# Will this change to a Trainium2 kernel pass its check?

The kernel runs 4 model parts in a row (lintf, samvit, mingru, tinystar) on the 8 cores of one Trainium2 chip. It is written with Tile and Bass and kept as a source tree under src/, which a build step joins into one file. The check builds it, runs it in the instruction-level simulator with the race detector on, and compares the outputs with a reference. The source before the change passes.

## The change

~~~diff
--- a/src/common/elu.py
+++ b/src/common/elu.py
@@ -1,7 +1,7 @@
 from src.common.isa import ALU, FN
-def elu1(p, out, bank, low, grown, mark):
+def elu1(p, out, bank, low, grown, mark, free=None):
     v, half = bank.ap, bank.ap.shape[-1] // 2
-    m = p.act.after(mark).activation(low, v, FN.Relu, scale=-1.0)
+    m = p.act.after(mark, free).activation(low, v, FN.Relu, scale=-1.0)
     for h in (slice(0, half), slice(half, 2 * half)):
         g = p.act.after(m).activation(grown[:, h], low[:, h], FN.Exp, scale=-1.0)
         out_mark = p.dve.after(g).scalar_tensor_tensor(out[:, h], v[:, h], 0.0, grown[:, h], ALU.max, ALU.add)
--- a/src/lintf/attend.py
+++ b/src/lintf/attend.py
@@ -44,5 +44,6 @@
 def stage(p):
     spin(p, 6, 5, p.ident_ready)
     hT = norm(p)
-    return share(p, keys_values(p, hT))
+    kv = keys_values(p, hT)
+    return kv[0], share(p, kv)
 
--- a/src/lintf/mix.py
+++ b/src/lintf/mix.py
@@ -2,31 +2,30 @@
 from src.common.isa import ALU
 from src.common.mm import bias_col, bias_row, chain, cols_by, rows_by
 from src.common.turn import bf16, turn
-from src.common.warm import spin
 from src.lintf import config as C
 ALL = slice(0, 512)
 RESIDUAL = 7
-def queries(p):
+def queries(p, k):
     t, bank = p.t, p.bank[5]
     for j in range(4):
         s = slice(j * 128, j * 128 + 128)
         steps = cols_by(t("l.hT"), t("l.wq"), s) + [bias_col(p, t("l.rows"), C.ROW_Q, s, 128)]
-        m = chain(p, bank.ap[:, s], steps)
-    return elu1(p, t("l.qT").rearrange("p j r -> p (j r)"), bank, t("l.low"), t("l.exp"), m)
+        m = chain(p, bank.ap[:, s], steps, p.stream.mark("l.wq"))
+    return elu1(p, t("l.qT").rearrange("p j r -> p (j r)"), bank, t("l.low"), t("l.exp"), m, k)
 def residual(p):
     t = p.t
-    return chain(p, p.bank[RESIDUAL].ap, [(t("ident"), t("l.x")), bias_row(p, t("l.rows"), C.ROW_O, ALL, 128)], part="first")
-def summed(p):
+    return chain(p, p.bank[RESIDUAL].ap, [(t("ident"), t("l.x")), bias_row(p, t("l.rows"), C.ROW_O, ALL, 128)], p.bank[RESIDUAL].free, part="first")
+def summed(p, states):
     t, bank = p.t, p.bank[6]
     out = bank.ap[:, 0:260]
-    m = chain(p, out, [(t("ident"), t("l.states")[:, s, :]) for s in range(8)])
+    m = chain(p, out, [(t("ident"), t("l.states")[:, s, :]) for s in range(8)], [states.there, bank.free])
     return p.act.after(m).copy(t("l.state").rearrange("p j f -> p (j f)"), out)
 def ratio(p, q, state):
     t, pair = p.t, p.pairs[0]
     for par in range(2):
         lo, out = par * 64, pair[:, par, 0:260].rearrange("p (j f) -> p j f", j=4)
         for j in range(4):
-            lane = p.pe.after(q, state)
+            lane = p.pe.after(q, state, p.bank[par].free)
             m = (lane if j == 3 else lane.quiet).matmul(out[:, j, :], t("l.qT")[lo : lo + 64, j, :], t("l.state")[lo : lo + 64, j, :], start=True, stop=True)
     both = pair[:, :, 0:260].rearrange("p a (j f) -> p a j f", j=4)
     den = t("l.den")
@@ -41,11 +40,10 @@
     b = p.act.after(high).copy(t("l.mT")[:, 2:4, :], src(3))
     p.bank[2].free, p.bank[3].free = a, b
     return [a, b]
-def stage(p):
-    q = queries(p)
+def stage(p, k, states):
+    q = queries(p, k)
     residual(p)
-    spin(p, 4, 12)
-    state = summed(p)
+    state = summed(p, states)
     mT = ratio(p, q, state)
-    return chain(p, p.bank[RESIDUAL].ap, rows_by(p.t("l.mT"), p.t("l.wo"), ALL), mT, part="next")
+    return chain(p, p.bank[RESIDUAL].ap, rows_by(p.t("l.mT"), p.t("l.wo"), ALL), [mT, p.stream.mark("l.wo")], part="next")
 
--- a/src/lintf/mlp.py
+++ b/src/lintf/mlp.py
@@ -24,9 +24,9 @@
 def stage(p, x1):
     t, bank = p.t, p.bank[RESIDUAL]
     p.act.engine.preload_act_table(FN.Gelu_apprx_tanh)
-    spin(p, 4, 7)
+    spin(p, 4, 6)
     h2 = norm(p, x1)
-    hid = up_gelu(p, t("l.hid"), t("l.h2T"), t("l.up"), t("l.cols"), C.BIAS_UP, (0, 1, 2, 3), h2, [p.stream.mark("l.up1", "l.up2", "l.up3")] * 4)
+    hid = up_gelu(p, t("l.hid"), t("l.h2T"), t("l.up"), t("l.cols"), C.BIAS_UP, (0, 1, 2, 3), h2, [p.stream.mark("l.up0", "l.up1", "l.up2", "l.up3")] * 4)
     steps = [(t("l.hid")[:, j, :], t("l.down")[:, j, :], hid[j], p.stream.mark(f"l.down{j // 8}")) for j in range(16)]
     m = chain(p, bank.ap, [bias_row(p, t("l.rows"), C.ROW_DOWN, ALL, 128)] + steps, bank.free, part="next")
     return p.dve.after(m).tensor_copy(t("l.pair")[:, 1, :], bank.ap)
--- a/src/mingru/mlp.py
+++ b/src/mingru/mlp.py
@@ -11,11 +11,10 @@
     return p.bank[RESIDUAL].ap[: C.ROWS, :]
 def early(p):
     t = p.t
-    spin(p, 1, 6)
-    chain(p, residual(p), [(t("m.order"), t("m.y1")[:, 0:512]), bias_row(p, t("m.rows"), 0, ALL, C.ROWS)], part="first")
-def stage(p):
+    chain(p, residual(p), [(t("m.order"), t("m.y1")[:, 0:512]), bias_row(p, t("m.rows"), 0, ALL, C.ROWS)], p.bank[RESIDUAL].free, part="first")
+def stage(p, trail):
     t, rows = p.t, C.ROWS
-    x1 = chain(p, residual(p), rows_by(t("m.gT"), t("m.wo"), ALL), part="next")
+    x1 = chain(p, residual(p), rows_by(t("m.gT"), t("m.wo"), ALL), [trail.there, p.stream.mark("m.wo")], part="next")
     p.stream.through("t.wv", after=x1)
     spin(p, 1, 6)
     root = t("root")[:, 0:1]
@@ -28,7 +27,7 @@
         for b, w in ((gb, t("m.gate")), (ub, t("m.up"))):
             for n in range(4):
                 j = 4 * c + n
-                m = chain(p, p.bank[b].ap[:, n * rows : n * rows + rows], [(w[:, k, j * 128 : j * 128 + 128], t("m.h2T")[:, k, :]) for k in range(4)], h2)
+                m = chain(p, p.bank[b].ap[:, n * rows : n * rows + rows], [(w[:, k, j * 128 : j * 128 + 128], t("m.h2T")[:, k, :]) for k in range(4)], [h2, p.stream.mark("m.gate", "m.up"), p.bank[b].free])
             if b == gb:
                 view = lambda bank: bank.ap[:, 0 : 4 * rows].rearrange("p (n r) -> p n r", n=4)
                 g = p.act.after(m).activation(t("m.sg")[:, 4 * c : 4 * c + 4, :], view(p.bank[gb]), FN.Silu)
--- a/src/mingru/plan.py
+++ b/src/mingru/plan.py
@@ -23,13 +23,13 @@
         ("m.down", (128, 12, 512), BF16),
     ]),
     *pack("act", 0, (A, T), [("m.y1", (64, 768), BF16)]),
-    *pack("act", 2048, (A, G), [
+    *pack("act", 2048, (A, M), [
         ("m.total", (64, 2), F32),
         ("m.junk", (64, 512), BF16),
         ("m.xn", (64, 512), BF16),
         ("m.piece", (128, 4, 48), BF16),
     ]),
-    *pack("act", 5120, (G, G), [
+    *pack("act", 5120, (A, M), [
         ("m.th", (128, 320), F32),
         ("m.keep", (128, 320), F32),
         ("m.feed", (128, 320), F32),
@@ -37,7 +37,7 @@
         ("m.side", (128, 320), F32),
         ("m.g", (128, 8, 40), BF16),
     ]),
-    *pack("act", 2048, (M, T), [
+    *pack("act", 12288, (A, T), [
         ("m.xn2", (40, 512), BF16),
         ("m.h2T", (128, 4, 40), BF16),
         ("m.sg", (128, 12, 40), F32),
--- a/src/mingru/scan.py
+++ b/src/mingru/scan.py
@@ -7,12 +7,12 @@
     p.act.engine.preload_act_table(FN.Silu)
     m = consts.columns(p, t("m.vec"), t("m.cols")[:, 0:2], 7, None, p.act)
     p.pool.after(m).tensor_scalar(t("m.cols")[:, 2:3], t("m.cols")[:, 1:2], C.SHIFT, 0.5, ALU.add, ALU.mult)
-def stage(p):
+def stage(p, pieces):
     t, cols = p.t, p.t("m.cols")
     f, u, y = (p.bank[b].ap[:, 0 : C.LENGTH] for b in (4, 5, 6))
     x = t("m.pieces").rearrange("p r (k m j) -> p k m r j", k=4, j=4)
     over = lambda w: [(w[:, k, :], x[:, k, 0:10, :, :]) for k in range(4)]
-    mf, mu, my = chain(p, f, over(t("m.wf"))), chain(p, u, over(t("m.wu"))), chain(p, y, over(t("m.wy")))
+    mf, mu, my = chain(p, f, over(t("m.wf")), [pieces.there, p.stream.mark("m.wf", "m.wu", "m.wy"), [p.bank[b].free for b in (4, 5, 6)]]), chain(p, u, over(t("m.wu"))), chain(p, y, over(t("m.wy")))
     th, keep, feed, trail, side = (t("m." + n) for n in ("th", "keep", "feed", "trail", "side"))
     a = p.act.after(mf).activation(th, f, FN.Tanh, bias=cols[:, 2:3], scale=0.5)
     k = p.dve.after(a).tensor_scalar(keep, th, 0.5, 0.5, ALU.mult, ALU.add)
--- a/src/mingru/windows.py
+++ b/src/mingru/windows.py
@@ -8,12 +8,12 @@
     p.pool.tensor_tensor(t("m.fold"), ident[:, 0:64], ident[:, 64:128], ALU.add)
     p.pool.tensor_copy(t("m.order")[:, 0 : C.CRIT], ident[:N, C.REST : C.ROWS])
     p.pool.tensor_copy(t("m.order")[:, C.CRIT : C.ROWS], ident[:N, 0 : C.REST])
-def stage(p):
-    t, fold, halves = p.t, p.t("m.fold"), p.t("s.halves")
+def stage(p, halves):
+    t, fold, src = p.t, p.t("m.fold"), p.t("s.halves")
     low, twin, high = p.bank[0], p.bank[1], p.bank[2]
-    a = chain(p, low.ap[:N, :], [(fold, halves[:, 0:512])])
-    b = chain(p, twin.ap[:N, :], [(fold, halves[:, 0:512])])
-    c = chain(p, high.ap[:N, 0:256], [(fold, halves[:, 512:768])])
+    a = chain(p, low.ap[:N, :], [(fold, src[:, 0:512])], halves)
+    b = chain(p, twin.ap[:N, :], [(fold, src[:, 0:512])])
+    c = chain(p, high.ap[:N, 0:256], [(fold, src[:, 512:768])])
     y = p.dve.after(a).tensor_copy(t("m.y1")[:, 0:512], low.ap[:N, :])
     total, root = t("m.total")[:, 0:1], t("m.total")[:, 1:2]
     s = p.act.after(b).activation(t("m.junk"), twin.ap[:N, :], FN.Square, accum_out=total)
@@ -22,8 +22,8 @@
     xn = p.dve.after(y, s).scalar_tensor_tensor(t("m.xn"), t("m.y1")[:, 0:512], root, t("m.ga"), ALU.mult, ALU.mult)
     c = p.act.after(c).copy(t("m.y1")[:, 512:768], high.ap[:N, 0:256])
     (m,) = turn(p, t("m.xn"), (3,), ([0, 1, 2, 3],), xn)
-    src = bf16(p.bank[3])[:, 0 : 4 * N].rearrange("p (k r) -> p k r", k=4)
-    piece = p.dve.after(m).tensor_copy(t("m.piece"), src[:, :, 0 : C.SENT])
+    turned = bf16(p.bank[3])[:, 0 : 4 * N].rearrange("p (k r) -> p k r", k=4)
+    piece = p.dve.after(m).tensor_copy(t("m.piece"), turned[:, :, 0 : C.SENT])
     low.free, twin.free, high.free, p.bank[3].free = y, s, c, piece
-    return piece
+    return piece, c
 
--- a/src/samvit/attend.py
+++ b/src/samvit/attend.py
@@ -4,7 +4,6 @@
 from src.common.mm import bias_row, chain, cols_by, rows_by
 from src.common.norm import centred, statistics
 from src.common.turn import bf16, scaled, turn
-from src.common.warm import spin
 from src.samvit import config as C
 EVEN, ODD = 5, 6
 def prepare(p):
@@ -14,7 +13,6 @@
     p.dve.tensor_scalar(t("s.half")[:2, :], t("s.rows")[:2, :], 0.5, None, ALU.mult)
     for par, b in enumerate((EVEN, ODD)):
         chain(p, p.bank[b].ap[:, 0:384], [(t("flip"), t("s.hank")[:, par::2, :])], part="first")
-    spin(p, 4, 12)
 def norm(p, side):
     t, cols = p.t, p.t("s.cols")
     x = t("s.x").rearrange("p a f -> p (a f)")
--- a/src/samvit/mlp.py
+++ b/src/samvit/mlp.py
@@ -8,18 +8,18 @@
 RESIDUAL, PARTIAL = 1, 2
 def halves(p, pair):
     return [p.pairs[pair][:, 0, :], p.pairs[pair][:, 1, 0:256]]
-def early(p):
+def early(p, mT):
     t, x = p.t, p.t("s.x").rearrange("p a f -> p (a f)")
     for c, out in enumerate(halves(p, RESIDUAL)):
         cols = C.COLS[c]
         steps = [(t("ident"), x[:, C.CHUNKS[c]]), bias_row(p, t("s.rows"), C.ROW_O, cols, 128)]
-        steps += [(t("s.mT")[:, k, :], t("s.own")[:, k, cols]) for k in range(3)]
-        chain(p, out, steps, part="first")
-def projected(p):
+        steps += [(t("s.mT")[:, k, :], t("s.own")[:, k, cols], mT) for k in range(3)]
+        chain(p, out, steps, [p.bank[2].free, p.bank[3].free], part="first")
+def projected(p, heads):
     t = p.t
     other = t("s.other").rearrange("p (k r) -> p k r", k=3)
     for c, out in enumerate(halves(p, RESIDUAL)):
-        x1 = chain(p, out, [(other[:, k, :], t("s.far")[:, k, C.COLS[c]]) for k in range(3)], part="next")
+        x1 = chain(p, out, [(other[:, k, :], t("s.far")[:, k, C.COLS[c]]) for k in range(3)], [heads.there, p.stream.mark("s.far")], part="next")
     return x1
 def norm(p, x1):
     t, cols = p.t, p.t("s.cols")
@@ -37,19 +37,18 @@
         marks.append(m)
     xh = p.act.after(xn).activation(t("s.xh"), row, FN.Copy, scale=0.5)
     return marks, xh
-def stage(p):
+def stage(p, heads):
     t = p.t
     p.act.engine.preload_act_table(FN.Gelu_apprx_tanh)
-    spin(p, 4, 10)
-    x1 = projected(p)
+    x1 = projected(p, heads)
     p.stream.through("t.kn", after=x1)
-    spin(p, 4, 7)
+    spin(p, 4, 6)
     h2, xh = norm(p, x1)
-    hid = up_gelu(p, t("s.hid"), t("s.h2T"), t("s.up"), t("s.cols"), C.BIAS_UP, (0, 1, 6, 7), h2, [None] * 3)
+    hid = up_gelu(p, t("s.hid"), t("s.h2T"), t("s.up"), t("s.cols"), C.BIAS_UP, (0, 1, 6, 7), h2, [p.stream.mark("s.up0", "s.up1", "s.up2")] * 3)
     for c, out in enumerate(halves(p, PARTIAL)):
         steps = [bias_row(p, t("s.half"), C.ROW_DOWN, C.COLS[c], 128)]
         steps += [(t("s.hid")[:, j, :], t("s.down")[:, j, C.COLS[c]], hid[j], p.stream.mark(f"s.down{j // 6}")) for j in range(12)]
-        m = chain(p, out, steps)
+        m = chain(p, out, steps, p.bank[4 + c].free)
         m = p.dve.after(m, xh).tensor_tensor(t("s.part")[:, C.COLS[c]], out, t("s.xh")[:, C.COLS[c]], ALU.add)
     return m
 
--- a/src/samvit/plan.py
+++ b/src/samvit/plan.py
@@ -23,7 +23,7 @@
         ("s.xn", (128, 768), BF16),
         ("s.mT", (128, 3, 128), BF16),
     ]),
-    *pack("act", 4096, (A, A), [
+    *pack("act", 4096, (A, M), [
         ("s.hT", (128, 6, 128), BF16),
         ("s.qT", (128, 3, 128), BF16),
         ("s.kT", (128, 3, 128), BF16),
@@ -33,7 +33,7 @@
         ("s.pr", (128, 2, 3, 128), BF16),
         ("s.prT", (128, 2, 3, 128), BF16),
     ]),
-    *pack("act", 4096, (M, M), [
+    *pack("act", 11392, (A, M), [
         ("s.xh", (128, 768), F32),
         ("s.h2T", (128, 6, 128), BF16),
         ("s.hid", (128, 12, 128), BF16),
--- a/src/schedule.py
+++ b/src/schedule.py
@@ -36,60 +36,52 @@
         fill(p, nc.sync.partition_id())
         side = nc.vector.snap(nc.vector.partition_id() // 4)
         p.gathered = slots.gathered(p)
-        with p.section("l_attend"):
+        with p.section("lintf"):
             p.stream.through("l.up0")
             consts.make(p)
-            mine = l_attend.stage(p)
+            k, mine = l_attend.stage(p)
             states = exchange.gather(p, "states", t("l.states"), t("l.mine").rearrange("p j f -> p (j f)"), mine)
-            p.stream.through("l.down1", after=states.here)
-        with p.section("l_mlp"):
-            p.stream.through("s.own")
-            y = l_mlp.stage(p, l_mix.stage(p))
+            p.stream.through("s.own", after=states.here)
+            y = l_mlp.stage(p, l_mix.stage(p, k, states))
             rows = exchange.swap(p, "rows", t("l.pair")[:, 0, :], t("l.pair")[:, 1, :], y)
             p.stream.through("s.far", after=rows.here)
-        with p.section("s_attend"):
+        with p.section("samvit"):
             s_attend.prepare(p)
             qk, v = s_attend.stage(p, side)
             exchange.gather(p, "y0", p.gathered["y0"], t("l.pair")[:, 1, :], v)
+            m_windows.prepare(p)
             mT = s_scores.stage(p, qk, v)
             heads = exchange.swap(p, "heads", t("s.other"), t("s.mT").rearrange("p j r -> p (j r)"), mT)
             p.stream.through("s.down1", after=heads.here)
-        with p.section("s_mlp"):
-            m_windows.prepare(p)
-            s_mlp.early(p)
-            part = s_mlp.stage(p)
-            halves = exchange.scatter(p, "halves", t("s.halves"), t("s.part"), part, "R (m S j) c -> S (R m j) c", m=4, j=4)
-        with p.section("m_scan"):
+            s_mlp.early(p, mT)
+            part = s_mlp.stage(p, heads)
+            exchange.scatter(p, "halves", t("s.halves"), t("s.part"), part, "R (m S j) c -> S (R m j) c", m=4, j=4)
+        with p.section("mingru"):
             m_scan.prepare(p)
             t_keys.turn(p, range(0, 6), (4, 5), t_keys.double(p))
-            piece = m_windows.stage(p)
+            piece, y1 = m_windows.stage(p, None)
             pieces = exchange.gather(p, "pieces", t("m.pieces"), t("m.piece").rearrange("p k r -> p (k r)"), piece)
             p.stream.through("m.up", after=pieces.here)
-        with p.section("m_gates"):
             t_keys.turn(p, range(6, 12), (0, 1))
-            g = m_scan.stage(p)
-            exchange.scatter(p, "trail", t("m.gT"), t("m.g"), g)
-            exchange.gather(p, "y1", p.gathered["y1"], t("m.y1"), g)
+            g = m_scan.stage(p, pieces)
+            trail = exchange.scatter(p, "trail", t("m.gT"), t("m.g"), g)
+            exchange.gather(p, "y1", p.gathered["y1"], t("m.y1"), y1)
+            m_mlp.early(p)
+            m_mlp.stage(p, trail)
         outputs.by_rank(p, p.outs[0], p.gathered["y0"])
-        with p.section("m_mlp"):
-            m_mlp.early(p)
-            m_mlp.stage(p)
-        with p.section("t_attend"):
+        outputs.by_fours(p, p.outs[1], p.gathered["y1"], 0, 16, 0)
+        with p.section("tinystar"):
             p.stream.through("t.down")
             t_query.prepare(p)
             q, kv = t_query.stage(p)
             mT = t_attend.stage(p, q, *kv)
             t_mlp.early(p)
             h2 = t_mlp.project(p, mT)
-            exchange.gather(p, "h2s", t("t.h2s"), t("t.h2T").rearrange("p k r -> p (k r)"), h2)
+            h2s = exchange.gather(p, "h2s", t("t.h2s"), t("t.h2T").rearrange("p k r -> p (k r)"), h2)
             exchange.gather(p, "y2", p.gathered["y2"], t("m.y2"), h2)
-        outputs.by_fours(p, p.outs[1], p.gathered["y1"], 0, 16, 0)
+            shares = exchange.scatter(p, "shares", t("t.shares"), t("t.part"), t_mlp.stage(p, h2s), "R p (S c) -> S p R c")
+            exchange.gather(p, "all", t("t.all"), t("t.y"), t_total.stage(p, shares))
         outputs.by_fours(p, p.outs[2], p.gathered["y2"], 7, 3, 0)
         outputs.by_fours(p, p.outs[2], p.gathered["y2"], 0, 7, 3)
-        with p.section("t_mlp"):
-            part = t_mlp.stage(p)
-            exchange.scatter(p, "shares", t("t.shares"), t("t.part"), part, "R p (S c) -> S p R c")
-        with p.section("t_sum"):
-            exchange.gather(p, "all", t("t.all"), t("t.y"), t_total.stage(p))
-        nc.sync.dma_start(out=p.outs[3], in_=t("t.all").rearrange("p s c -> p (s c)"))
+        nc.scalar.dma_start(out=p.outs[3], in_=t("t.all").rearrange("p s c -> p (s c)"))
 
--- a/src/tinystar/mlp.py
+++ b/src/tinystar/mlp.py
@@ -23,16 +23,16 @@
     m, src = turned(p, t("t.xn"), range(6), 1, xn)
     h2 = affine(p, t("t.h2T"), src, C.GAIN_M, C.BIAS_M, m)
     p.act.engine.preload_act_table(FN.Gelu_apprx_tanh)
-    p.act.after(xn).copy(t("t.x1"), row)
+    p.bank[4].free = p.bank[5].free = p.act.after(xn).copy(t("t.x1"), row)
     return h2
-def stage(p):
+def stage(p, h2s):
     t = p.t
     x = t("t.h2s").rearrange("p s (k m j) -> p k m s j", k=6, j=4)
-    hid = up_gelu(p, t("t.hid"), x, t("t.up"), t("t.cols"), C.BIAS_UP, (0, 1, 2), None, [None] * 3, per_bank=1)
+    hid = up_gelu(p, t("t.hid"), x, t("t.up"), t("t.cols"), C.BIAS_UP, (0, 1, 2), h2s.there, [p.stream.mark("t.up")] * 3, per_bank=1)
     marks = []
     for c, out in enumerate(banks(p, C.TOTAL)):
-        steps = [(t("t.sel"), t("t.x1")[:, C.COLS[c]]), bias_row(p, t("t.eighth"), C.ROW_DOWN, C.COLS[c], C.TOTAL)] + [(t("t.hid")[:, j, :], t("t.down")[:, j, C.COLS[c]], hid[j]) for j in range(3)]
-        m = chain(p, out, steps)
+        steps = [(t("t.sel"), t("t.x1")[:, C.COLS[c]]), bias_row(p, t("t.eighth"), C.ROW_DOWN, C.COLS[c], C.TOTAL)] + [(t("t.hid")[:, j, :], t("t.down")[:, j, C.COLS[c]], hid[j], p.stream.mark("t.down")) for j in range(3)]
+        m = chain(p, out, steps, p.bank[4 + c].free)
         marks.append(p.dve.after(m).tensor_copy(t("t.part")[:, C.COLS[c]], out) if c == 0 else p.act.after(m).copy(t("t.part")[:, C.COLS[c]], out))
     return marks
 
--- a/src/tinystar/plan.py
+++ b/src/tinystar/plan.py
@@ -26,7 +26,7 @@
         ("t.up", (128, 6, 384), BF16),
         ("t.down", (128, 3, 768), BF16),
     ]),
-    *pack("act", 11520, (A, S), [
+    *pack("act", 2048, (A, S), [
         ("t.xn", (12, 768), BF16),
         ("t.hT", (128, 6, 12), BF16),
         ("t.hf", (128, 6, 12), F32),
--- a/src/tinystar/total.py
+++ b/src/tinystar/total.py
@@ -1,6 +1,6 @@
 from src.common.isa import ALU, X
-def stage(p):
+def stage(p, shares):
     t = p.t
-    m = p.dve.tensor_reduce(t("t.sum"), t("t.shares").rearrange("p r c -> p c r"), X, ALU.add)
+    m = p.dve.after(shares.there).tensor_reduce(t("t.sum"), t("t.shares").rearrange("p r c -> p c r"), X, ALU.add)
     return p.dve.after(m).tensor_copy(t("t.y"), t("t.sum"))
 
~~~

## Review

The diff replaces ten section blocks in src/schedule.py by four and adds explicit marks, so what a section boundary orders decides much. Which imports, helper calls and setup does src/schedule.py hold around the sections, and in what order do the stages run before the change?

~~~text
$ cat -n src/schedule.py | sed -n '1,80p'
1	from contextlib import ExitStack
2	from src.common import consts, exchange, outputs, slots
3	from src.common.program import Program
4	from src.lintf import attend as l_attend
5	from src.lintf import loads as l_loads
6	from src.lintf import mix as l_mix
7	from src.lintf import mlp as l_mlp
8	from src.lintf import plan as l_plan
9	from src.mingru import loads as m_loads
10	from src.mingru import mlp as m_mlp
11	from src.mingru import plan as m_plan
12	from src.mingru import scan as m_scan
13	from src.mingru import windows as m_windows
14	from src.samvit import attend as s_attend
15	from src.samvit import loads as s_loads
16	from src.samvit import mlp as s_mlp
17	from src.samvit import plan as s_plan
18	from src.samvit import scores as s_scores
19	from src.tinystar import attend as t_attend
20	from src.tinystar import keys as t_keys
21	from src.tinystar import loads as t_loads
22	from src.tinystar import mlp as t_mlp
23	from src.tinystar import plan as t_plan
24	from src.tinystar import query as t_query
25	from src.tinystar import total as t_total
26	PLAN = [*consts.PLAN, *slots.PLAN, *l_plan.PLAN, *s_plan.PLAN, *m_plan.PLAN, *t_plan.PLAN]
27	def fill(p, core):
28	    m_own, m_late = m_loads.batches(p)
29	    t_own, t_first, t_late = t_loads.batches(p, core)
30	    for batches in (l_loads.batches(p), s_loads.batches(p, core), m_own, t_own, m_late, t_first, t_late):
31	        p.stream.add(batches)
32	def run(tc, ins, outs):
33	    with ExitStack() as stack, tc.manual_schedule():
34	        p = Program(tc, ins, outs, PLAN, stack)
35	        t, nc = p.t, p.nc
36	        fill(p, nc.sync.partition_id())
37	        side = nc.vector.snap(nc.vector.partition_id() // 4)
38	        p.gathered = slots.gathered(p)
39	        with p.section("l_attend"):
40	            p.stream.through("l.up0")
41	            consts.make(p)
42	            mine = l_attend.stage(p)
43	            states = exchange.gather(p, "states", t("l.states"), t("l.mine").rearrange("p j f -> p (j f)"), mine)
44	            p.stream.through("l.down1", after=states.here)
45	        with p.section("l_mlp"):
46	            p.stream.through("s.own")
47	            y = l_mlp.stage(p, l_mix.stage(p))
48	            rows = exchange.swap(p, "rows", t("l.pair")[:, 0, :], t("l.pair")[:, 1, :], y)
49	            p.stream.through("s.far", after=rows.here)
50	        with p.section("s_attend"):
51	            s_attend.prepare(p)
52	            qk, v = s_attend.stage(p, side)
53	            exchange.gather(p, "y0", p.gathered["y0"], t("l.pair")[:, 1, :], v)
54	            mT = s_scores.stage(p, qk, v)
55	            heads = exchange.swap(p, "heads", t("s.other"), t("s.mT").rearrange("p j r -> p (j r)"), mT)
56	            p.stream.through("s.down1", after=heads.here)
57	        with p.section("s_mlp"):
58	            m_windows.prepare(p)
59	            s_mlp.early(p)
60	            part = s_mlp.stage(p)
61	            halves = exchange.scatter(p, "halves", t("s.halves"), t("s.part"), part, "R (m S j) c -> S (R m j) c", m=4, j=4)
62	        with p.section("m_scan"):
63	            m_scan.prepare(p)
64	            t_keys.turn(p, range(0, 6), (4, 5), t_keys.double(p))
65	            piece = m_windows.stage(p)
66	            pieces = exchange.gather(p, "pieces", t("m.pieces"), t("m.piece").rearrange("p k r -> p (k r)"), piece)
67	            p.stream.through("m.up", after=pieces.here)
68	        with p.section("m_gates"):
69	            t_keys.turn(p, range(6, 12), (0, 1))
70	            g = m_scan.stage(p)
71	            exchange.scatter(p, "trail", t("m.gT"), t("m.g"), g)
72	            exchange.gather(p, "y1", p.gathered["y1"], t("m.y1"), g)
73	        outputs.by_rank(p, p.outs[0], p.gathered["y0"])
74	        with p.section("m_mlp"):
75	            m_mlp.early(p)
76	            m_mlp.stage(p)
77	        with p.section("t_attend"):
78	            p.stream.through("t.down")
79	            t_query.prepare(p)
80	            q, kv = t_query.stage(p)
~~~

The lines show seven sections before line 77, marks already taken for states, rows, heads and pieces, and no mark passed to m_windows.stage at line 65. The import at line 3 points to src/common/program.py. What does Program.section order at its entry and exit, and how is bank.free handled?

~~~text
$ cat -n src/common/program.py | sed -n '1,80p'
1	from contextlib import contextmanager
2	from src.common.arena import Arena
3	from src.common.lanes import EPOCH, Lane
4	from src.common.stream import Stream
5	class Bank:
6	    def __init__(self, ap):
7	        self.ap, self.free = ap, None
8	class Program:
9	    def __init__(self, tc, ins, outs, plan, stack):
10	        self.tc, self.nc = tc, tc.nc
11	        nc = tc.nc
12	        self.ins = {k: v[tuple(slice(None) for _ in v.shape)] for k, v in ins.items()}
13	        self.outs = [v[:, :] for v in outs]
14	        engines = dict(pe=nc.tensor, act=nc.scalar, dve=nc.vector, pool=nc.gpsimd)
15	        self.lanes = {k: Lane(k, e, tc.alloc_semaphore("lane_" + k)) for k, e in engines.items()}
16	        self.pe, self.act, self.dve, self.pool = (self.lanes[k] for k in engines)
17	        self.arena = Arena(tc, plan, stack)
18	        self.pairs = self.arena.pairs
19	        self.bank = [Bank(self.pairs[i // 2][:, i % 2, :]) for i in range(8)]
20	        self.stream = Stream(self)
21	        self.entered = False
22	    def t(self, name):
23	        return self.arena.ap(name)
24	    @contextmanager
25	    def section(self, name):
26	        done = {}
27	        EPOCH[0] += 1
28	        with self.tc.tile_critical(name=name, done=done):
29	            for lane in self.lanes.values():
30	                lane.begin()
31	            for bank in self.bank:
32	                bank.free = None
33	            self.stream.begin()
34	            self.finished, self.foreign = {}, []
35	            yield
36	            self.stream.finish(done)
37	            for sem, count, ap in self.foreign:
38	                done.setdefault((sem, count), []).append(whole(ap))
39	            for lane in self.lanes.values():
40	                assert lane.covered, f"{name}: the last instructions of {lane.name} raise nothing"
41	                if lane.count:
42	                    late = [whole(a) for n, a in lane.touched.items() if n not in self.finished]
43	                    done.setdefault((lane.sem, lane.count), []).extend(late)
44	            for tensor, mark in self.finished.values():
45	                done.setdefault((mark.sem, mark.count), []).append(tensor)
46	    def finish(self, ap, mark):
47	        self.finished[ap.tensor.name] = (whole(ap), mark)
48	def whole(ap):
49	    t = ap.tensor
50	    return t[tuple(slice(None) for _ in t.shape)]
~~~

Section entry sets each bank.free to None and raises EPOCH; at exit a done table maps semaphore counts to the tensors touched, and finish can register a mark for a tensor. Line 3 imports Lane from src/common/lanes.py. How does Lane handle marks, None marks and marks of an earlier epoch, and when do touched tensors get recorded?

~~~text
$ cat -n src/common/lanes.py | sed -n '1,80p'
1	EPOCH = [0]
2	class Mark:
3	    def __init__(self, sem, count):
4	        self.sem, self.count, self.epoch = sem, count, EPOCH[0]
5	class Quiet:
6	    def __init__(self, lane):
7	        self.lane = lane
8	    def __getattr__(self, op):
9	        return lambda *args, **how: self.lane.issue(op, False, args, how)
10	class Lane:
11	    def __init__(self, name, engine, sem):
12	        self.name, self.engine, self.sem = name, engine, sem
13	        self.quiet = Quiet(self)
14	        self.begin()
15	    def begin(self):
16	        self.count, self.covered, self.seen, self.touched = 0, True, {}, {}
17	    def after(self, *marks):
18	        for m in marks:
19	            if isinstance(m, (list, tuple)):
20	                self.after(*m)
21	            elif m is not None and m.epoch == EPOCH[0] and self.seen.get(id(m.sem), 0) < m.count:
22	                self.engine.wait_ge(m.sem, m.count)
23	                self.seen[id(m.sem)] = m.count
24	        return self
25	    def issue(self, op, marked, args, how):
26	        for a in (*args, *how.values()):
27	            tensor = getattr(a, "tensor", None)
28	            if tensor is not None and tensor.name not in self.touched:
29	                self.touched[tensor.name] = a
30	        inst = getattr(self.engine, op)(*args, **how)
31	        self.covered = marked
32	        if not marked:
33	            return None
34	        inst.then_inc(self.sem, 1)
35	        self.count += 1
36	        return Mark(self.sem, self.count)
37	    def __getattr__(self, op):
38	        return lambda *args, **how: self.issue(op, True, args, how)
~~~

The lines of src/common/program.py show that the section's exit puts the entries of foreign and finished into the done table. Line 2 of src/schedule.py imports exchange, whose returns carry here and there in the diff. What does exchange wait for before sending, what are here and there, and which semaphores and counts serve them?

~~~text
$ cat -n src/common/exchange.py | sed -n '1,80p'
1	from concourse.replica_groups import get_cc_xor_peer_info
2	from src.common.isa import GROUP
3	from src.common.lanes import Mark
4	CORES_PER_NODE = 128
5	class Sent:
6	    def __init__(self, here, there):
7	        self.here, self.there = here, there
8	def _semaphores(p, name):
9	    return [p.tc.alloc_semaphore(f"{name}_{end}", fresh=True) for end in ("in", "out")]
10	def _track(p, arrived, n, dst, sent, m, src):
11	    p.foreign += [(arrived, n, dst), (sent, m, src)]
12	    return Sent(Mark(sent, m), Mark(arrived, n))
13	def _broadcast(p, name, dst, src, ready, **how):
14	    arrived, sent = _semaphores(p, name)
15	    pool = p.pool.after(ready).engine
16	    if not p.entered:
17	        how["bir_kernel_barrier"], p.entered = GROUP, True
18	    trigger = pool.remote_dma_broadcast_einops(dst, src, remote_sem=arrived, local_sem=sent, **how)
19	    return _track(p, arrived, trigger.ins.remote_sem_inc(), dst, sent, pool.remote_dma_broadcast_local_sem_inc, src)
20	def gather(p, name, every, mine, ready):
21	    return _broadcast(p, name, every, mine, ready, repeat="R p f -> S p R f")
22	def scatter(p, name, out, mine, ready, pattern="R p S f -> S p R f", **sizes):
23	    return _broadcast(p, name, out, mine, ready, rearrange=pattern, sizes=sizes or None)
24	def swap(p, name, theirs, mine, ready):
25	    arrived, sent = _semaphores(p, name)
26	    pool = p.nc.gpsimd
27	    for arm in pool.switch_core_id(n=CORES_PER_NODE):
28	        peer = get_cc_xor_peer_info(arm.logical, 4)
29	        pool.wait_ge(ready.sem, ready.count)
30	        pool.remote_dma(theirs, mine, remote_sem=arrived, local_sem=sent, pid=peer.peer_pid, routing_id=peer.peer_routing_id, dma_engine_mask=peer.peer_dma_mask)
31	    n = bin(peer.peer_dma_mask).count("1")
32	    return _track(p, arrived, n, theirs, sent, n, mine)
~~~

Lane.after skips None and marks of another epoch; exchange gives here as the sent mark and there as the arrived mark, each on fresh semaphores. In the diff s_mlp.early now follows s_scores.stage inside one section and waits only for mT and for free of banks 2 and 3. Which banks does the stage in src/samvit/scores.py use, and which free marks does it set?

~~~text
$ cat -n src/samvit/scores.py | sed -n '1,60p'
1	from src.common.isa import ALU, FN, X
2	from src.common.turn import bf16
3	from src.samvit.attend import EVEN, ODD
4	MIX = 7
5	def scores(p, par, qk):
6	    t, lo, bank = p.t, par * 64, p.bank[(EVEN, ODD)[par]]
7	    for j in range(3):
8	        lane = p.pe.after(qk)
9	        m = (lane if j == 2 else lane.quiet).matmul(bank.ap[:, j * 128 : j * 128 + 128], t("s.qT")[lo : lo + 64, j, :], t("s.kT")[lo : lo + 64, j, :], start=False, stop=True, skip_group_check=True)
10	    return m
11	def softmax(p, par, m):
12	    t, bank = p.t, p.bank[(EVEN, ODD)[par]]
13	    s = bank.ap[:, 0:384].rearrange("p (j r) -> p j r", j=3)
14	    top, total, pr = t("s.top")[:, par, :], t("s.sum")[:, par, :], t("s.pr")[:, par, :, :]
15	    m = p.dve.after(m).tensor_reduce(top, s, X, ALU.max, negate=True)
16	    for j in range(3):
17	        m = p.act.after(m).activation(pr[:, j, :], s[:, j, :], FN.Exp, bias=top[:, j : j + 1], accum_out=total[:, j : j + 1])
18	    bank.free = m
19	    return m
20	def normalise(p, par, m):
21	    t = p.t
22	    total, pr = t("s.sum")[:, par, :], t("s.pr")[:, par, :, :]
23	    m = p.dve.after(m).reciprocal(total, total)
24	    marks = [p.dve.after(m).tensor_scalar(pr[:, j, :], pr[:, j, :], total[:, j : j + 1], None, ALU.mult) for j in range(3)]
25	    return marks
26	def mixed(p, par, marks, v):
27	    t, lo, bank = p.t, par * 64, p.bank[par]
28	    dst = bf16(bank)[:, 0:384].rearrange("p (j r) -> p j r", j=3)
29	    for j in range(3):
30	        lane = p.pe.after(marks[j], bank.free)
31	        m = (lane if j == 2 else lane.quiet).transpose(dst[:, j, :], t("s.pr")[:, par, j, :], t("ident"))
32	    if par == 0:
33	        m = p.dve.after(m).tensor_copy(t("s.prT")[:, par, :, :], dst)
34	    else:
35	        m = p.act.after(m).copy(t("s.prT")[:, par, :, :], dst)
36	    bank.free = m
37	    return m
38	def stage(p, qk, v):
39	    t, out = p.t, p.bank[MIX].ap[:, 0:384].rearrange("p (j r) -> p j r", j=3)
40	    raw = [scores(p, par, qk) for par in range(2)]
41	    raised = [softmax(p, par, raw[par]) for par in range(2)]
42	    turned = [mixed(p, par, normalise(p, par, raised[par]), v) for par in range(2)]
43	    for par in range(2):
44	        for j in range(3):
45	            lane = p.pe.after(turned[par], v, p.bank[MIX].free)
46	            last = par == 1 and j == 2
47	            m = (lane if last else lane.quiet).matmul(out[par * 64 : par * 64 + 64, j, :], t("s.v")[:, 2 * j + par, :], t("s.prT")[:, par, j, :], start=True, stop=True)
48	    return p.dve.after(m).tensor_copy(t("s.mT"), out)
~~~

Banks 5 and 6 get free at line 18, banks 0 and 1 at line 36, and bank 7 gets no free mark; its reader is the DVE copy of line 48, whose mark is mT. The diff lets s_mlp write banks 2 to 5 in the same section. Which banks does src/samvit/attend.py, named in the diff, fill and free, with which engines?

~~~text
$ cat -n src/samvit/attend.py | sed -n '8,80p'
8	from src.samvit import config as C
9	EVEN, ODD = 5, 6
10	def prepare(p):
11	    t = p.t
12	    p.act.engine.preload_act_table(FN.Exp)
13	    p.cols_s = consts.columns(p, t("s.vec"), t("s.cols"), 7, None, p.act)
14	    p.dve.tensor_scalar(t("s.half")[:2, :], t("s.rows")[:2, :], 0.5, None, ALU.mult)
15	    for par, b in enumerate((EVEN, ODD)):
16	        chain(p, p.bank[b].ap[:, 0:384], [(t("flip"), t("s.hank")[:, par::2, :])], part="first")
17	    spin(p, 4, 12)
18	def norm(p, side):
19	    t, cols = p.t, p.t("s.cols")
20	    x = t("s.x").rearrange("p a f -> p (a f)")
21	    m = p.dve.tensor_copy(t("s.x"), t("l.pair")[:, bass.ds(side, 1), :])
22	    root = statistics(p, x, C.CHUNKS, t("stat"), t("mean"), t("root")[:, 0:1], C.EPS, m)
23	    xn = centred(p, t("s.xn")[:, 0:512], x, t("mean"), t("root")[:, 0:1], root)
24	    low, high = turn(p, t("s.xn")[:, 0:512], (0, 1), ([0, 1], [2, 3]), xn)
25	    marks = []
26	    for lane, bank, turned, tiles in ((p.dve, 0, low, (0, 4, 1, 5)), (p.act, 1, high, (2, 3))):
27	        for i in tiles:
28	            n = i % 4 - 2 * bank
29	            m = scaled(p, lane, t("s.hT")[:, i, :], bf16(p.bank[bank])[:, n * 128 : n * 128 + 128],
30	                       cols[:, C.GAIN_A + i : C.GAIN_A + i + 1], cols[:, C.BIAS_A + i : C.BIAS_A + i + 1], [turned, p.cols_s])
31	        p.bank[bank].free = m
32	        marks.append(m)
33	    return marks
34	def project(p, hT):
35	    t, cols = p.t, p.t("s.cols")
36	    qb, kb, vb = p.bank[2], p.bank[3], p.bank[4]
37	    for j in range(3):
38	        s = slice(j * 128, j * 128 + 128)
39	        q = chain(p, qb.ap[:, s], cols_by(t("s.hT"), t("s.wq"), s), hT)
40	    for j in range(3):
41	        s = slice(j * 128, j * 128 + 128)
42	        k = chain(p, kb.ap[:, s], cols_by(t("s.hT"), t("s.wk"), s))
43	    v = chain(p, vb.ap[:, 0:384], rows_by(t("s.hT"), t("s.wv"), slice(0, 384)) + [bias_row(p, t("s.rows"), C.ROW_V, slice(0, 384), 128)])
44	    for j in range(3):
45	        s = slice(j * 128, j * 128 + 128)
46	        q = p.dve.after(q).tensor_scalar(t("s.qT")[:, j, :], qb.ap[:, s], cols[:, C.BIAS_Q + j : C.BIAS_Q + j + 1], C.SCALE, ALU.add, ALU.mult)
47	        k = p.act.after(k).activation(t("s.kT")[:, j, :], kb.ap[:, s], FN.Identity, bias=cols[:, C.BIAS_K + j : C.BIAS_K + j + 1])
48	    v = p.dve.after(v).tensor_copy(t("s.v"), vb.ap[:, 0:384].rearrange("p (h f) -> p h f", h=6))
49	    qb.free, kb.free, vb.free = q, k, v
50	    return [q, k], v
51	def stage(p, side):
52	    return project(p, norm(p, side))
~~~

The lines of src/samvit/scores.py show that free marks are set by hand, there for banks 5, 6, 0 and 1. The merged sections rest on a mark that covers the readers of each reused bank, and on a wait for that mark before the bank is written again. Which lines of src/common outside those already read set or use free, and for which banks?

~~~text
$ grep -rnE '\.free|def |for c, out in enumerate|chain\(' src/common
src/common/mm.py:1:def chain(p, out, steps, ready=None, part=None):
src/common/mm.py:7:def rows_by(xT, w, cols):
src/common/mm.py:9:def cols_by(xT, w, cols):
src/common/mm.py:11:def bias_row(p, stack, i, cols, rows):
src/common/mm.py:14:def bias_col(p, stack, i, cols, rows):
src/common/slots.py:15:def gathered(p):
src/common/turn.py:2:def bf16(bank, rows=128):
src/common/turn.py:4:def turn(p, src, banks, tiles, ready):
src/common/turn.py:11:            lane = p.pe.after(ready, p.bank[b].free)
src/common/turn.py:15:def scaled(p, lane, out, src, gain, bias, mark):
src/common/norm.py:2:def statistics(p, x, chunks, stat, mean, root, eps, ready):
src/common/norm.py:9:def centred(p, out, x, mean, root, mark):
src/common/norm.py:12:def mean_square(p, x, junk, total, root, eps, ready):
src/common/warm.py:1:def spin(p, bank, count, after=None):
src/common/warm.py:6:        lane = p.pe.after(after, p.bank[bank].free)
src/common/outputs.py:1:def by_rank(p, out, gathered):
src/common/outputs.py:3:def by_fours(p, out, gathered, first, count, at):
src/common/arena.py:18:def pack(region, start, span, items):
src/common/arena.py:28:def check(plan):
src/common/arena.py:35:    def __init__(self, tc, plan, stack):
src/common/arena.py:44:    def ap(self, name):
src/common/arena.py:50:def shape_of(t):
src/common/stream.py:4:    def __init__(self, name, loads, queue="sync"):
src/common/stream.py:7:    def __init__(self, program):
src/common/stream.py:12:    def begin(self):
src/common/stream.py:14:    def add(self, batches):
src/common/stream.py:16:    def through(self, name, after=None):
src/common/stream.py:24:    def issue(self, batch):
src/common/stream.py:36:    def move(self, dst, src, ready):
src/common/stream.py:41:    def mark(self, *names):
src/common/stream.py:43:    def finish(self, done):
src/common/lanes.py:3:    def __init__(self, sem, count):
src/common/lanes.py:6:    def __init__(self, lane):
src/common/lanes.py:8:    def __getattr__(self, op):
src/common/lanes.py:11:    def __init__(self, name, engine, sem):
src/common/lanes.py:15:    def begin(self):
src/common/lanes.py:17:    def after(self, *marks):
src/common/lanes.py:25:    def issue(self, op, marked, args, how):
src/common/lanes.py:37:    def __getattr__(self, op):
src/common/consts.py:12:def make(p):
(64 lines in all)
~~~

src/samvit/attend.py line 49 frees banks 2, 3 and 4 with their last reads, which the new chains name; the grep shows turn and spin wait for free. Open: bytes shared by tiles now live together, bank 5 in queries, bank 7 after scores, and s.halves with a None mark. src/common/arena.py holds pack and check. How are spans, offsets and tiles turned into memory?

~~~text
$ cat -n src/common/arena.py | sed -n '1,60p'
1	from concourse import mybir
2	from src.common.isa import BF16, F32
3	STAGES = ("l_attend", "l_mlp", "s_attend", "s_mlp", "m_scan", "m_gates", "m_mlp", "t_attend", "t_mlp", "t_sum")
4	SIZES = {
5	    "const": 14592,
6	    "w1": 49152,
7	    "w2": 61440,
8	    "w3": 11264,
9	    "w4": 27648,
10	    "recv": 17408,
11	    "act": 22528,
12	}
13	START = {}
14	for _name, _size in SIZES.items():
15	    START[_name] = sum(SIZES[k] for k in START)
16	TOTAL = sum(SIZES.values())
17	WIDTH = {BF16: 2, F32: 4}
18	def pack(region, start, span, items):
19	    out, at = [], start
20	    for name, shape, dtype in items:
21	        free = WIDTH[dtype]
22	        for n in shape[1:]:
23	            free *= n
24	        out.append((name, START[region] + at, free, shape, dtype, (STAGES.index(span[0]), STAGES.index(span[1]))))
25	        at += (free + 31) // 32 * 32
26	    assert at <= SIZES[region], f"{region}: {at} bytes packed, {SIZES[region]} in the region"
27	    return out
28	def check(plan):
29	    assert len({p[0] for p in plan}) == len(plan), "two tensors of one name"
30	    for i, (a, at, n, _, _, span) in enumerate(plan):
31	        for b, bt, m, _, _, other in plan[:i]:
32	            if at < bt + m and bt < at + n and span[0] <= other[1] and other[0] <= span[1]:
33	                raise AssertionError(f"{a} and {b} share bytes in one stage")
34	class Arena:
35	    def __init__(self, tc, plan, stack):
36	        check(plan)
37	        nc = self.nc = tc.nc
38	        base = (nc.sbuf_base + 63) // 64 * 64
39	        pad = base - nc.sbuf_base
40	        stack.enter_context(nc.sbuf_tensor("arena", [128, TOTAL + pad], mybir.dt.uint8))
41	        self.plan = {p[0]: p for p in plan}
42	        self.base, self.placed = base, {}
43	        self.pairs = [stack.enter_context(nc.psum_tensor(f"pair{i}", [128, 2, 512], F32)) for i in range(4)]
44	    def ap(self, name):
45	        if name not in self.placed:
46	            _, at, _, shape, dtype, _ = self.plan[name]
47	            self.placed[name] = self.nc.alloc_sbuf_tensor_at(name, list(shape), dtype, offset=self.base + at)
48	        t = self.placed[name]
49	        return t[tuple(slice(None) for _ in shape_of(t))]
50	def shape_of(t):
51	    return t.shape
~~~

Arena places tiles at fixed offsets; check compares the stage spans named in the plans, so nothing there ties a span to the real section. The diff moves m_windows.prepare, which writes m.fold and m.order, ahead of s_scores.stage. Which packs of src/ have which region, start and span, and which tiles stand in m.fold's pack and in the samvit ones?

~~~text
$ grep -rnE 'pack\(\"|^A, |^[A-Z].* = .*_|\"(m\.(fold|order|cols)|s\.(top|prT|v|mT|own|cols|half|part|other|halves)|t\.(fr|kn|wv))\"' src
src/main.py:2:ALL = ("core_a", "core_b", "hbm")
src/tinystar/query.py:57:    v = chain(p, vb.ap[:B, 0:64], rows_by(t("t.hT"), t("t.wv"), slice(0, 64)) + [bias_row(p, rows, C.ROW_V, slice(0, 64), B)])
src/tinystar/config.py:8:VECTORS = ("g_a", "b_a", "b_q", "g_m", "b_m", "b_up")
src/tinystar/plan.py:3:FIRST, A, M, S = "l_attend", "t_attend", "t_mlp", "t_sum"
src/tinystar/plan.py:5:    *pack("const", 10240, (FIRST, S), [
src/tinystar/plan.py:14:    *pack("w4", 0, (FIRST, A), [
src/tinystar/plan.py:15:        ("t.kn", (128, 12, 6, 64), BF16),
src/tinystar/plan.py:19:    *pack("w1", 36864, ("s_attend", A), [
src/tinystar/plan.py:22:        ("t.wv", (128, 6, 64), BF16),
src/tinystar/plan.py:24:    *pack("w2", 20480, ("m_scan", S), [
src/tinystar/plan.py:29:    *pack("act", 11520, (A, S), [
src/tinystar/plan.py:45:    *pack("w2", 0, (A, S), [
src/tinystar/plan.py:49:    *pack("w2", 9216, (M, S), [
src/tinystar/loads.py:37:        Batch("t.kn", cache(p, core, "k", t("t.kn"))),
src/tinystar/keys.py:9:            src = t("t.kn")[:, b, 2 * i : 2 * i + 2, :].rearrange("p j e -> p (j e)")
src/tinystar/keys.py:15:    return p.dve.tensor_copy(t("t.kn")[64:128, :, 5, :], t("t.kn")[0:64, :, 5, :])
src/samvit/config.py:5:VECTORS = ("g_a", "b_a", "b_q", "b_k", "g_m", "b_m", "b_up")
src/samvit/config.py:6:ROWS = ("b_o", "b_down", "b_v")
src/samvit/mlp.py:16:        steps += [(t("s.mT")[:, k, :], t("s.own")[:, k, cols]) for k in range(3)]
src/samvit/mlp.py:20:    other = t("s.other").rearrange("p (k r) -> p k r", k=3)
src/samvit/mlp.py:25:    t, cols = p.t, p.t("s.cols")
src/samvit/mlp.py:45:    p.stream.through("t.kn", after=x1)
src/samvit/mlp.py:48:    hid = up_gelu(p, t("s.hid"), t("s.h2T"), t("s.up"), t("s.cols"), C.BIAS_UP, (0, 1, 6, 7), h2, [None] * 3)
src/samvit/mlp.py:50:        steps = [bias_row(p, t("s.half"), C.ROW_DOWN, C.COLS[c], 128)]
src/samvit/mlp.py:53:        m = p.dve.after(m, xh).tensor_tensor(t("s.part")[:, C.COLS[c]], out, t("s.xh")[:, C.COLS[c]], ALU.add)
src/samvit/plan.py:3:FIRST, A, M = "l_attend", "s_attend", "s_mlp"
src/samvit/plan.py:5:    *pack("const", 3072, (FIRST, M), [
src/samvit/plan.py:7:        ("s.cols", (128, 42), F32),
src/samvit/plan.py:9:        ("s.half", (3, 768), BF16),
src/samvit/plan.py:11:    *pack("w2", 0, (FIRST, M), [
src/samvit/plan.py:15:        ("s.own", (128, 3, 768), BF16),
src/samvit/plan.py:21:    *pack("act", 0, (A, M), [
src/samvit/plan.py:24:        ("s.mT", (128, 3, 128), BF16),
src/samvit/plan.py:26:    *pack("act", 4096, (A, A), [
src/samvit/plan.py:30:        ("s.v", (128, 6, 64), BF16),
src/samvit/plan.py:31:        ("s.top", (128, 2, 3), F32),
src/samvit/plan.py:34:        ("s.prT", (128, 2, 3, 128), BF16),
src/samvit/plan.py:36:    *pack("act", 4096, (M, M), [
src/samvit/plan.py:40:        ("s.part", (128, 768), BF16),
src/samvit/scores.py:14:    top, total, pr = t("s.top")[:, par, :], t("s.sum")[:, par, :], t("s.pr")[:, par, :, :]
(88 lines in all)
~~~

The grep showed samvit spans from l_attend, s_attend and s_mlp, and the samvit and tinystar act packs that the diff changes, but printed no line of src/mingru/plan.py, so m.fold's bytes stay open. That plan is in the diff. Which region and span hold m.fold and m.order, and what bytes do the act packs of mingru cover after the change?

~~~text
$ cat -n src/mingru/plan.py | sed -n '1,60p'
1	from src.common.arena import pack
2	from src.common.isa import BF16, F32
3	FIRST, A, G, M, T = "l_attend", "m_scan", "m_gates", "m_mlp", "t_attend"
4	PLAN = [
5	    *pack("const", 6656, (FIRST, M), [
6	        ("m.vec", (2, 128), BF16),
7	        ("m.cols", (128, 3), F32),
8	        ("m.rows", (1, 512), BF16),
9	        ("m.ga", (64, 512), BF16),
10	        ("m.gm", (40, 512), BF16),
11	        ("m.fold", (128, 64), BF16),
12	        ("m.order", (64, 40), BF16),
13	    ]),
14	    *pack("w3", 0, (FIRST, M), [
15	        ("m.wy", (128, 4, 128), BF16),
16	        ("m.wu", (128, 4, 128), BF16),
17	        ("m.wf", (128, 4, 128), BF16),
18	        ("m.wo", (128, 8, 512), BF16),
19	    ]),
20	    *pack("w1", 0, ("s_attend", M), [
21	        ("m.gate", (128, 4, 1536), BF16),
22	        ("m.up", (128, 4, 1536), BF16),
23	        ("m.down", (128, 12, 512), BF16),
24	    ]),
25	    *pack("act", 0, (A, T), [("m.y1", (64, 768), BF16)]),
26	    *pack("act", 2048, (A, G), [
27	        ("m.total", (64, 2), F32),
28	        ("m.junk", (64, 512), BF16),
29	        ("m.xn", (64, 512), BF16),
30	        ("m.piece", (128, 4, 48), BF16),
31	    ]),
32	    *pack("act", 5120, (G, G), [
33	        ("m.th", (128, 320), F32),
34	        ("m.keep", (128, 320), F32),
35	        ("m.feed", (128, 320), F32),
36	        ("m.trail", (128, 320), F32),
37	        ("m.side", (128, 320), F32),
38	        ("m.g", (128, 8, 40), BF16),
39	    ]),
40	    *pack("act", 2048, (M, T), [
41	        ("m.xn2", (40, 512), BF16),
42	        ("m.h2T", (128, 4, 40), BF16),
43	        ("m.sg", (128, 12, 40), F32),
44	        ("m.hid", (128, 12, 40), BF16),
45	        ("m.y2", (40, 512), BF16),
46	    ]),
47	]
~~~

m.fold and m.order lie in const from l_attend to m_mlp, so their earlier write shares no bytes; the moved act pack starts at 12288, past 5120 + 5*1280 + 640 = 12160. The queries hunk waits for k but not for bank 5's free. Which banks does src/lintf/attend.py use, and what is kv[0]?

~~~text
$ cat -n src/lintf/attend.py | sed -n '1,50p'
1	from src.common import consts
2	from src.common.elu import elu1
3	from src.common.mm import bias_row, chain, rows_by
4	from src.common.norm import centred, statistics
5	from src.common.turn import bf16, scaled, turn
6	from src.common.warm import spin
7	from src.lintf import config as C
8	ALL = slice(0, 512)
9	def norm(p):
10	    t, cols = p.t, p.t("l.cols")
11	    root = statistics(p, t("l.x"), [ALL], t("stat"), t("mean"), t("root")[:, 0:1], C.EPS, p.stream.mark("l.x"))
12	    xn = centred(p, t("l.xn"), t("l.x"), t("mean"), t("root")[:, 0:1], root)
13	    ready = consts.columns(p, t("l.vec"), cols, 7, p.stream.mark("l.vec"), p.act)
14	    low, high = turn(p, t("l.xn"), (0, 1), ([0, 1], [2, 3]), xn)
15	    marks = []
16	    for lane, bank, turned, first in ((p.dve, 0, low, 0), (p.act, 1, high, 2)):
17	        src = bf16(p.bank[bank])
18	        for n in range(2):
19	            k = first + n
20	            m = scaled(p, lane, t("l.hT")[:, k, :], src[:, n * 128 : n * 128 + 128],
21	                       cols[:, C.GAIN_A + k : C.GAIN_A + k + 1], cols[:, C.BIAS_A + k : C.BIAS_A + k + 1], [turned, ready])
22	        p.bank[bank].free = m
23	        marks.append(m)
24	    return marks
25	def keys_values(p, hT):
26	    t, rows = p.t, p.t("l.rows")
27	    ones = p.pool.memset(t("l.v")[:, :, 64:65], 1.0)
28	    biases = [p.ident_ready, p.stream.mark("l.rows")]
29	    kb, vb = p.bank[2], p.bank[3]
30	    k = chain(p, kb.ap, rows_by(t("l.hT"), t("l.wk"), ALL) + [bias_row(p, rows, C.ROW_K, ALL, 128)], [hT, biases, p.stream.mark("l.wk")])
31	    v = chain(p, vb.ap, rows_by(t("l.hT"), t("l.wv"), ALL) + [bias_row(p, rows, C.ROW_V, ALL, 128)], [p.stream.mark("l.wv")])
32	    k = elu1(p, t("l.k"), kb, t("l.low"), t("l.exp"), k)
33	    v = p.act.after(v).copy(t("l.v")[:, :, 0:64], vb.ap.rearrange("p (h f) -> p h f", h=8))
34	    vb.free = v
35	    return [k, v, ones]
36	def share(p, kv):
37	    t, bank = p.t, p.bank[4]
38	    out = bank.ap[:, 0:260].rearrange("p (j f) -> p j f", j=4)
39	    for h in range(8):
40	        lo = (h % 2) * 64
41	        lane = p.pe.after(kv)
42	        m = (lane if h == 7 else lane.quiet).matmul(out[lo : lo + 64, h // 2, :], t("l.k")[:, h * 64 : h * 64 + 64], t("l.v")[:, h, :], start=True, stop=True)
43	    return p.dve.after(m).tensor_copy(t("l.mine"), out)
44	def stage(p):
45	    spin(p, 6, 5, p.ident_ready)
46	    hT = norm(p)
47	    return share(p, keys_values(p, hT))
~~~

kv[0] is the DVE mark of elu1, and the queries' DVE mark q follows share's read of bank 4. Still open: the scan.py hunk shows Pool writing m.cols[:, 2:3] in prepare and ACT reading it after mf alone, formerly across a section. Do the documents say that an engine's later trigger follows its earlier writes in time?

~~~text
$ grep -rnE '[Ss]ame[- ]engine|program order|race detector|[Ii]n[- ]order|vector clock|happens[- ]before' docs
(library or docs, not printed)
~~~

The m.cols hazard stays open and is weighed below the closed ones. Does the changed kernel pass the check?

## Verdict

1. The change merges ten sections into four. Before, program.py:36-45 published counts per tensor at each section end; now marks and bank.free, enforced by lanes.py:17-24, order accesses inside a section.
2. Samvit PSUM: scores.py:48 reads bank 7 without setting free. The early chains carry mT on their PE steps, so later PE writes to bank 7 follow it. attend.py:49 frees banks 2, 3 and 4, scores.py:18 frees bank 5; the new chains name these marks.
3. Lintf: kv[0] is elu1's DVE mark, so l.low and l.exp are guarded. The share copy of bank 4 precedes the queries' DVE mark q, which PE awaits in ratio before the later spin.
4. The None given to m_windows.stage loses nothing: lanes.py:21 skips a mark of another epoch, and s.halves is published through foreign (exchange.py:11, program.py:37).
5. Bytes: m.fold lies in const from l_attend to m_mlp. The mingru pack from 5120 ends at 12160, below 12288; arena.py:28-33 checks the other spans.
6. The y1 gather waits for c, but Pool has already awaited g for trail.
7. Heaviest risk, open: Pool writes m.cols[:, 2:3] and ACT reads it after mf alone. The Pool trigger of the own pieces awaits piece, which follows Pool's later pow through waits on DVE and PE; the pieces then reach PE, then mf; this likely orders them. The unread up_gelu, stream and t_keys are also open. Likely outcome: the check passes.

Forecast: passes.

## The check

~~~text
tile_stack_lintf_samvit_mingru_tinystar.py: 43 modules, 1381 lines
Relative error of output 0 in the simulator: 2.728e-03
Relative error of output 1 in the simulator: 4.133e-03
Relative error of output 2 in the simulator: 5.144e-03
Relative error of output 3 in the simulator: 6.153e-03
1 passed
~~~

## What the pass rests on

The changed kernel passes, with output errors from 2.728e-03 to 6.153e-03. The candidate wait is heads.there in s_mlp.projected, since the section boundary after the heads swap is gone. Line 2 of src/schedule.py imports slots. Which tile's bytes does s.other share, and which region holds it?

~~~text
$ cat -n src/common/slots.py | sed -n '1,40p'
1	from src.common.arena import pack
2	from src.common.isa import BF16
3	PLAN = pack("recv", 0, ("l_attend", "t_sum"), [
4	    ("l.states", (128, 8, 260), BF16),
5	    ("l.pair", (128, 2, 512), BF16),
6	    ("s.other", (128, 384), BF16),
7	    ("s.halves", (128, 768), BF16),
8	    ("m.pieces", (128, 8, 192), BF16),
9	    ("m.gT", (128, 8, 40), BF16),
10	    ("t.h2s", (128, 8, 72), BF16),
11	    ("t.shares", (96, 8, 96), BF16),
12	    ("t.all", (96, 8, 96), BF16),
13	])
14	OUTPUTS = {"y0": (128, 8, 512), "y1": (64, 8, 768), "y2": (40, 8, 512)}
15	def gathered(p):
16	    return {n: p.nc.dram_tensor("gathered_" + n, list(s), BF16)[:, :, :] for n, s in OUTPUTS.items()}
~~~

The grep over src/common found chain in src/common/mm.py. Does chain wait for the whole ready list before its first matmul, so that taking heads.there away takes the sole explicit wait of projected on arrival?

~~~text
$ cat -n src/common/mm.py | sed -n '1,20p'
1	def chain(p, out, steps, ready=None, part=None):
2	    for i, (a, b, *marks) in enumerate(steps):
3	        last = i == len(steps) - 1
4	        lane = p.pe.after(ready, marks)
5	        m = (lane if last else lane.quiet).matmul(out, a, b, start=part != "next" and i == 0, stop=last, skip_group_check=part is not None)
6	    return m
7	def rows_by(xT, w, cols):
8	    return [(xT[:, k, :], w[:, k, cols]) for k in range(xT.shape[1])]
9	def cols_by(xT, w, cols):
10	    return [(w[:, k, cols], xT[:, k, :]) for k in range(xT.shape[1])]
11	def bias_row(p, stack, i, cols, rows):
12	    n = i + 1
13	    return (p.t("ident")[:n, i : i + 1].to_broadcast([n, rows]), stack[:n, cols])
14	def bias_col(p, stack, i, cols, rows):
15	    n = i + 1
16	    return (stack[:n, cols], p.t("ident")[:n, i : i + 1].to_broadcast([n, rows]))
~~~

src/common/slots.py gives s.other its own bytes in recv for all stages, so no older tile fills them; src/common/mm.py line 4 hands ready to Lane.after before each matmul, which waits once for a count not yet seen, so heads.there stands before the first read. Does the kernel fail when that mark alone is taken out of projected, and with which message?

In projected, heads.there makes PE wait until the peer's remote DMA has put its heads into s.other. Before the change the boundary between s_attend and s_mlp published that arrival through foreign; after the merge both ends stand in one section, and the other marks that PE follows there, such as mT, the local product that precedes the swap, say nothing of the arrival. Without the mark PE should reach the s.far matmuls before the transfer arrives and read bytes of s.other that nothing has written, since its slot in recv is its own.

~~~diff
--- a/src/samvit/mlp.py
+++ b/src/samvit/mlp.py
@@ -19,7 +19,7 @@
     t = p.t
     other = t("s.other").rearrange("p (k r) -> p k r", k=3)
     for c, out in enumerate(halves(p, RESIDUAL)):
-        x1 = chain(p, out, [(other[:, k, :], t("s.far")[:, k, C.COLS[c]]) for k in range(3)], [heads.there, p.stream.mark("s.far")], part="next")
+        x1 = chain(p, out, [(other[:, k, :], t("s.far")[:, k, C.COLS[c]]) for k in range(3)], [p.stream.mark("s.far")], part="next")
     return x1
 def norm(p, x1):
     t, cols = p.t, p.t("s.cols")
~~~

The build should succeed and the run should stop in the simulator at a PE matmul of projected in src/samvit/mlp.py, likely with an uninitialized read of s.other; if not, the race detector should report a RaceCondition on s.other.

~~~text
tile_stack_lintf_samvit_mingru_tinystar.py: 43 modules, 1381 lines
E   concourse.bass_interp.WorkerFailure: Worker process crashed during simulation: 1 (exit code 1), 2 (exit code 1), 3 (exit code 1), 4 (exit code 1), 5 (exit code 1), 6 (exit code 1), 7 (exit code 1), 8 (exit code 1)
E   Worker 1 raised RuntimeError: Attempt to read data for sbuf tensor timed_kernel/s.other_1113 (id: 86) accessed memory that's uninitialized [len(self.mem_ids) = 137]
E   caused by RuntimeError: in instruction I-1518: OpDebugInfo(OpDebugInfoData { op_name: None, tensorizer_id: None, filename: Some("tile_stack_lintf_samvit_mingru_tinystar.py"), lineno: Some(94), bass_funcname: Some("common_lanes__Lane.issue"), kernel_name: Some("test_tile_stack_lintf_samvit_mingru_tinystar:timed_kernel"), 
E   (The other workers' errors are in this exception's `raised`, and on stderr.)
1 failed
~~~

## Why

The change merges s_attend and s_mlp into one section and hands `heads`, the result of the swap, to `s_mlp.stage`. In `projected` in src/samvit/mlp.py, `heads.there` is the mark of the arrival in `s.other`; `chain` passes it to `Lane.after`, which makes PE wait before the first matmul there. The changed kernel passed; with that mark alone removed, worker 1 stopped on an uninitialized read of `s.other`. The runs isolate this wait alone: they neither show what orders the Pool write of `m.cols[:, 2:3]` before ACT's read nor test the bank marks. In these runs, the read of `s.other` held where a section boundary or an explicit mark ordered it after the arrival, and failed where neither did.

Read before the verdict: src/schedule.py:1-80, src/common/program.py:1-80, src/common/lanes.py:1-80, src/common/exchange.py:1-80, src/samvit/scores.py:1-60, src/samvit/attend.py:8-80, src/common/arena.py:1-60, src/mingru/plan.py:1-60, src/lintf/attend.py:1-50.
